# Will this change to a Trainium2 kernel pass its check?

The kernel runs 3 model parts in a row (nomic, lumina, bloom560) on the 8 cores of one Trainium2 chip. It is written with Tile and Bass and kept as a source tree under src/, which a build step joins into one file. The check builds it, runs it in the instruction-level simulator with the race detector on, and compares the outputs with a reference. The source before the change passes.

## The change

~~~diff
--- a/src/common/norm.py
+++ b/src/common/norm.py
@@ -1,4 +1,4 @@
-from src.common.names import ADD, EXP, LN, MUL, POW, SQUARE
+from src.common.names import ADD, EXP, IDENT, LN, MUL, POW, SQUARE
 class Norm:
     def __init__(self, k, x, c, sq, ln, r, nb, width, group, eps, banks):
         self.k, self.x, self.c, self.sq, self.ln, self.r = k, x, c, sq, ln, r
@@ -29,6 +29,19 @@
         self.deviations(ready)
         for b in range(0, self.nb, self.group):
             self.squares_of(b)
+    def apply(self, ready, gain, bias, out):
+        k, half, done = self.k, self.nb // 2, {}
+        k.act.wait(self.summed)
+        for b0 in (0, half):
+            c = self.c[:, b0 : b0 + half, :]
+            t = k.dve.do([ready], k.nc.vector.tensor_tensor, c, c, self.r.unsqueeze(1).to_broadcast([128, half, self.width]), MUL)
+            for b in range(b0, b0 + half):
+                scale, shift = gain[:, b : b + 1], bias[:, b : b + 1]
+                if b == b0:
+                    done[b] = k.act.do([t], k.nc.scalar.activation, out[:, b, :], self.c[:, b, :], IDENT, scale=scale, bias=shift)
+                else:
+                    done[b] = k.dve.do([t, self.summed], k.nc.vector.tensor_scalar, out[:, b, :], self.c[:, b, :], scale, shift, MUL, ADD)
+        return done
     def rstd_by_pool(self):
         k = self.k
         moved = k.free[self.banks[1]] = k.dve.do([self.squares], k.nc.vector.tensor_scalar, self.ln, self.var, 1.0 / (self.nb * 128), self.eps, MUL, ADD)
--- a/src/lumina/oproj.py
+++ b/src/lumina/oproj.py
@@ -36,8 +36,12 @@
             w.release(done)
         if o:
             norm.add(o - 1, xb[:, o - 1, :], cast)
-        ready = k.free[b] = dve.do([done], nc.vector.scalar_tensor_tensor, x[:, o, :], k.bank(b)[:, 0:OWN], gate[:, o : o + 1], xT[:, o % 6, :], MUL, ADD)
-        cast = act.do([ready], nc.scalar.copy, xb[:, o, :], x[:, o, :])
+        add = lambda out: dve.do([done], nc.vector.scalar_tensor_tensor, out, k.bank(b)[:, 0:OWN], gate[:, o : o + 1], xT[:, o % 6, :], MUL, ADD)
+        if o == KB - 1:
+            cast = add(xb[:, o, :])
+        ready = k.free[b] = add(x[:, o, :])
+        if o < KB - 1:
+            cast = act.do([ready], nc.scalar.copy, xb[:, o, :], x[:, o, :])
     norm.add(KB - 1, xb[:, KB - 1, :], cast)
     norm.center(ready)
     k.act.do([], nc.scalar.copy, k.at("b_x16")[:], x[:, 0:8, 0:16])
--- a/src/lumina/z.py
+++ b/src/lumina/z.py
@@ -10,7 +10,7 @@
     for b in range(6):
         norm.add(b, y0T[:, b], k.t["n_y0T"][b])
         if b % 3 == 2:
-            done = dve.do([k.t["n_y0T"][b]], nc.vector.tensor_copy, view(xT[:, b - 2 : b + 1, :]), y0T[:, b - 2 : b + 1])
+            done = dve.do([k.t["n_y0T"][i] for i in range(b - 2, b + 1)], nc.vector.tensor_copy, view(xT[:, b - 2 : b + 1, :]), y0T[:, b - 2 : b + 1])
     norm.center(done)
     fold.bias(k, 1)
     dve.wait(norm.rstd())
--- a/src/nomic/ffn.py
+++ b/src/nomic/ffn.py
@@ -1,5 +1,5 @@
 from src.common.linear import Weights, project
-from src.common.names import ADD, IDENT, MUL
+from src.common.names import ADD
 from src.common.norm import Norm
 from src.common.swiglu import SwiGLU
 from src.lumina import fold
@@ -11,6 +11,7 @@
     ffn = SwiGLU(k, "n", xb, k.t["n_xb"], Weights(k, "n_gate", 3, 2, 1024), Weights(k, "n_up", 3, 2, 1024), KB, FB, OWN, GROUP)
     for f in range(0, FB, GROUP):
         ffn.step(f)
+    nc.scalar.preload_act_table_set(k.EXP_LN)
     act.wait(pe.now)
     fold.take(k)
     w = Weights(k, "n_down", 3, 8, 256)
@@ -28,15 +29,14 @@
         if o:
             norm.add(o - 1, xb[:, o - 1, :], cast)
         fold.fold(k, o)
-        ready = k.free[b] = dve.do([done], nc.vector.scalar_tensor_tensor, x[:, o, :], k.bank(b)[:, 0:OWN], bias[:, o : o + 1], x[:, o, :], ADD, ADD)
-        cast = act.do([ready], nc.scalar.copy, xb[:, o, :], x[:, o, :])
+        add = lambda out: dve.do([done, k.t["n_res"]], nc.vector.scalar_tensor_tensor, out, k.bank(b)[:, 0:OWN], bias[:, o : o + 1], x[:, o, :], ADD, ADD)
+        if o == KB - 1:
+            cast = add(xb[:, o, :])
+        ready = k.free[b] = add(x[:, o, :])
+        if o < KB - 1:
+            cast = act.do([ready], nc.scalar.copy, xb[:, o, :], x[:, o, :])
     norm.add(KB - 1, xb[:, KB - 1, :], cast)
     norm.center(ready)
     fold.bias(k, 0)
-    dve.wait(norm.rstd())
-    y0T, gain, bias = k.at("n_y0T"), k.vec("nomic_g_m"), k.vec("nomic_b_m")
-    k.t["n_y0T"] = {}
-    for b in range(KB):
-        scaled = dve.tick(nc.vector.scalar_tensor_tensor(x[:, b, :], norm.c[:, b, :], gain[:, b : b + 1], norm.r, MUL, MUL))
-        k.t["n_y0T"][b] = act.do([scaled], nc.scalar.activation, y0T[:, b, :], x[:, b, :], IDENT, bias=bias[:, b : b + 1])
+    k.t["n_y0T"] = norm.apply(norm.rstd(), k.vec("nomic_g_m"), k.vec("nomic_b_m"), k.at("n_y0T"))
 
--- a/src/nomic/oproj.py
+++ b/src/nomic/oproj.py
@@ -1,5 +1,5 @@
 from src.common.linear import Weights, project
-from src.common.names import ADD, IDENT, MUL
+from src.common.names import ADD, MUL
 from src.common.norm import Norm
 from src.common.warm import warm
 from src.nomic.config import EPS, KB, OWN
@@ -19,16 +19,16 @@
             w.release(done)
         if o:
             norm.add(o - 1, xb[:, o - 1, :], cast)
+        if o == KB - 1:
+            cast = dve.do([done], nc.vector.tensor_tensor, xb[:, o, :], k.bank(b)[:, 0:OWN], ownT[:, o, :], ADD)
         ready = k.free[b] = dve.do([done], nc.vector.tensor_tensor, x[:, o, :], k.bank(b)[:, 0:OWN], ownT[:, o, :], ADD)
-        cast = act.do([ready], nc.scalar.copy, xb[:, o, :], x[:, o, :])
+        if o < KB - 1:
+            cast = act.do([ready], nc.scalar.copy, xb[:, o, :], x[:, o, :])
     norm.add(KB - 1, xb[:, KB - 1, :], cast)
     norm.center(ready)
     warm(k, 7, 4)
-    dve.wait(norm.rstd())
-    act.wait(norm.summed)
-    gain, bias = k.vec("nomic_g_a"), k.vec("nomic_b_a")
-    k.t["n_xb"] = {}
+    gain = k.vec("nomic_g_a")
+    k.t["n_xb"] = norm.apply(norm.rstd(), gain, k.vec("nomic_b_a"), xb)
     for b in range(KB):
-        scaled = dve.tick(nc.vector.scalar_tensor_tensor(x[:, b, :], norm.c[:, b, :], gain[:, b : b + 1], norm.r, MUL, MUL))
-        k.t["n_xb"][b] = act.do([scaled], nc.scalar.activation, xb[:, b, :], x[:, b, :], IDENT, bias=bias[:, b : b + 1])
+        k.t["n_res"] = k.pool.do([*k.t["n_xb"].values(), k.pool.now], nc.gpsimd.tensor_scalar, x[:, b, :], norm.c[:, b, :], gain[:, b : b + 1], None, MUL)
 
--- a/src/nomic/output.py
+++ b/src/nomic/output.py
@@ -6,7 +6,7 @@
     for h in range(2):
         b = 4 + h
         ps = k.bank(b, BF)[0:80, 0 : KB * 128].rearrange("p (b c) -> p b c", b=KB)
-        pe.wait(k.t["n_y0T"][KB - 1], k.free[b])
+        pe.wait(*k.t["n_y0T"].values(), k.free[b])
         for i in range(KB):
             inst = nc.tensor.transpose(ps[:, i, :], y0T[:, i, 80 * h : 80 * h + 80], k.ident)
         done = pe.tick(inst)
--- a/src/schedule.py
+++ b/src/schedule.py
@@ -35,18 +35,18 @@
         mod.product(k, 5)
     ex.send("mod", k.at("l_own")[:])
     with section(k, "nomic_tail"):
+        k.nc.scalar.preload_act_table_set(k.EXP_LN)
         heads.clear_max(k)
         l_inputs.tables(k)
         warm(k, 7, 2)
         oproj.run(k)
         ffn.run(k)
-        k.nc.scalar.preload_act_table_set(k.EXP_LN)
         z.run(k)
     ex.send("z", k.at("l_z")[:].rearrange("p b c -> p (b c)"))
     with section(k, "nomic_rows"):
         fold.split_bias(k)
         output.run(k)
-        warm(k, 5, 4)
+        warm(k, 5, 12)
     store_own_y0(k)
 def lumina(k, ex):
     with section(k, "lumina_qkv"):
~~~

## Review

The diff adds Norm.apply in src/common/norm.py, which scales norm.c in place on the vector engine and splits the affine step over two engines. How do self.c, self.r, self.summed and rstd get written and ticked in the lines around that hunk, and what does rstd return?

~~~text
$ cat -n src/common/norm.py | sed -n '1,70p'
1	from src.common.names import ADD, EXP, LN, MUL, POW, SQUARE
2	class Norm:
3	    def __init__(self, k, x, c, sq, ln, r, nb, width, group, eps, banks):
4	        self.k, self.x, self.c, self.sq, self.ln, self.r = k, x, c, sq, ln, r
5	        self.nb, self.width, self.group, self.eps = nb, width, group, eps
6	        self.banks = banks
7	        self.sum, self.var = (k.bank(b)[:, 0:width] for b in banks)
8	    def add(self, b, xb, ticket):
9	        k = self.k
10	        k.pe.wait(ticket, k.free[self.banks[0]] if b == 0 else None)
11	        inst = k.nc.tensor.matmul(self.sum, k.ones, xb, start=b == 0, stop=b == self.nb - 1)
12	        self.summed = k.pe.tick(inst)
13	    def deviations(self, ready):
14	        k, n, g = self.k, self.nb * 128, self.group
15	        k.dve.wait(ready, self.summed)
16	        self.centered, self.squared = {}, {}
17	        for b in range(0, self.nb, g):
18	            mean = self.sum.unsqueeze(1).to_broadcast([128, g, self.width])
19	            self.centered[b] = k.dve.tick(k.nc.vector.scalar_tensor_tensor(self.c[:, b : b + g, :], mean, -1.0 / n, self.x[:, b : b + g, :], MUL, ADD))
20	            self.squared[b] = k.act.do([self.centered[b]], k.nc.scalar.activation, self.sq[:, b : b + g, :], self.c[:, b : b + g, :], SQUARE)
21	        k.free[self.banks[0]] = self.centered[b]
22	    def squares_of(self, b):
23	        k = self.k
24	        k.pe.wait(self.squared[b], k.free[self.banks[1]] if b == 0 else None)
25	        for i in range(b, b + self.group):
26	            inst = k.nc.tensor.matmul(self.var, k.ones, self.sq[:, i, :], start=i == 0, stop=i == self.nb - 1)
27	        self.squares = k.pe.tick(inst)
28	    def center(self, ready):
29	        self.deviations(ready)
30	        for b in range(0, self.nb, self.group):
31	            self.squares_of(b)
32	    def rstd_by_pool(self):
33	        k = self.k
34	        moved = k.free[self.banks[1]] = k.dve.do([self.squares], k.nc.vector.tensor_scalar, self.ln, self.var, 1.0 / (self.nb * 128), self.eps, MUL, ADD)
35	        return k.pool.do([moved, k.pool.now], k.nc.gpsimd.tensor_tensor, self.r, self.ln, k.at("eps")[:, 2:3].to_broadcast([128, self.width]), POW)
36	    def rstd(self):
37	        k = self.k
38	        k.act.wait(self.squares)
39	        done = k.act.tick(k.nc.scalar.activation(self.ln, self.var, LN, scale=1.0 / (self.nb * 128), bias=k.eps[self.eps]))
40	        k.free[self.banks[1]] = done
41	        k.act.wait(done)
42	        return k.act.tick(k.nc.scalar.activation(self.r, self.ln, EXP, scale=-0.5))
~~~

Lines 36-42 show rstd returning the scalar-engine tick of the EXP write of self.r, and line 19 shows self.c written on dve. The new calls in Norm.apply and the pool residual go through k.dve.do, k.act.do and k.pool.do, so what do do, wait, tick and now mean in src/common/lanes.py, a likely home given its directory, and how are the semaphores counted?

~~~text
$ cat -n src/common/lanes.py | sed -n '1,60p'
1	class Lane:
2	    def __init__(self, tc, engine, name):
3	        self.engine, self.name = engine, name
4	        self.sem, self.count, self.seen = tc.alloc_semaphore(name), 0, {}
5	    def tick(self, inst):
6	        inst.then_inc(self.sem, 1)
7	        self.count += 1
8	        return self, self.count
9	    def wait(self, *tickets):
10	        for ticket in tickets:
11	            source, count = ticket or (self, 0)
12	            if self.seen.get(source.name, 0) < count:
13	                self.engine.wait_ge(source.sem, count)
14	                self.seen[source.name] = count
15	    def do(self, tickets, call, *args, **kw):
16	        self.wait(*tickets)
17	        return self.tick(call(*args, **kw))
18	    @property
19	    def now(self):
20	        return self, self.count
21	class Load:
22	    def __init__(self, tc, name):
23	        self.sem, self.name, self.count = tc.alloc_semaphore(name), name, 0
24	    def tick(self, inst):
25	        inst.then_inc(self.sem, 16)
26	        self.count += 16
27	        return self, self.count
~~~

The printed lines answer it: do waits, issues and adds one to a per-engine semaphore, and wait skips a ticket whose count the lane already saw. The diff's schedule hunk keeps heads.clear_max ahead of oproj.run, and its new pool chain counts on k.pool. Which lines of src/ use pool, gpsimd, clear_max, n_res or EXP_LN?

~~~text
$ grep -rnE 'gpsimd|pool|clear_max|n_res|EXP_LN|act_table' src
src/bloom/norm.py:14:    r = n.rstd_by_pool()
src/bloom/setup.py:9:    nc, pool, bias = k.nc, k.pool, k.at("b_bias")
src/bloom/setup.py:10:    k.t["b_dist"] = pool.do([pool.now], nc.gpsimd.iota, bias[:].rearrange("p (j n) -> p j n", j=4), [[-1, 4], [-4, 128]], base=S, channel_multiplier=0, allow_small_or_imprecise_dtypes=True)
src/bloom/setup.py:11:    k.t["b_zero"] = pool.do([pool.now], nc.gpsimd.memset, k.at("b_qbd")[:], 0.0)
src/schedule.py:38:        heads.clear_max(k)
src/schedule.py:43:        k.nc.scalar.preload_act_table_set(k.EXP_LN)
src/schedule.py:72:        k.nc.scalar.preload_act_table_set(k.EXP_TANH)
src/schedule.py:98:        k.section.finish(k.pool, [k.at("b_part0")], k.dve.now)
src/schedule.py:142:            k.section.finish(k.pool, [k.at(sent)], k.dve.now)
src/common/norm.py:32:    def rstd_by_pool(self):
src/common/norm.py:35:        return k.pool.do([moved, k.pool.now], k.nc.gpsimd.tensor_tensor, self.r, self.ln, k.at("eps")[:, 2:3].to_broadcast([128, self.width]), POW)
src/common/section.py:18:    k.section, lane = s, by = Section(k), by or k.pool
src/common/section.py:21:        lane.wait(k.pe.now, k.act.now, k.dve.now, k.pool.now)
src/common/core.py:7:    EXP_LN, EXP_TANH = "natural_log_exp_and_others", "exp_and_others"
src/common/core.py:12:        self.pe, self.act, self.dve, self.pool, self.sp = (
src/common/core.py:13:            Lane(tc, e, n) for e, n in ((nc.tensor, "pe"), (nc.scalar, "act"), (nc.vector, "dve"), (nc.gpsimd, "pool"), (nc.sync, "sp"))
src/common/consts.py:14:    nc, pool = k.nc, k.pool
src/common/consts.py:16:    zero = pool.tick(nc.gpsimd.memset(ident, 0.0))
src/common/consts.py:17:    pool.tick(nc.gpsimd.memset(k.at("ones")[:], 1.0))
src/common/consts.py:19:        pool.tick(nc.gpsimd.memset(k.at("eps")[:, i : i + 1], eps))
src/common/consts.py:20:    pool.wait(zero)
src/common/consts.py:21:    k.t["const"] = pool.tick(nc.gpsimd.affine_select(out=ident, in_=ident, compare_op=mybir.AluOpType.not_equal, fill=1.0, base=0, pattern=[[-1, 128]], channel_multiplier=1))
src/common/consts.py:28:        k.t["cond" if lane is cond else "rows"] = lane.tick(k.nc.gpsimd.dma_start(k.at("rows")[first : first + n, :], src.rearrange("(n p) -> n p", p=128)))
src/common/heads.py:2:    nc, dve, pool = k.nc, k.dve, k.pool
src/common/heads.py:5:    pool.do([zeroed, pool.now], nc.gpsimd.memset, k.at("kT")[64:65, :, :], 1.0)
src/common/heads.py:6:    k.t["ones"] = pool.do([pool.now], nc.gpsimd.memset, k.at("v")[:, :, :, 64:65], 1.0)
src/common/heads.py:8:def clear_max(k):
src/common/heads.py:9:    k.t["zeroed"] = k.pool.do([k.pe.now, k.pool.now], k.nc.gpsimd.memset, k.at("qT")[64:65, :, :], 0.0)
src/nomic/plan.py:13:        attn["n_pT0"].at, ("n_res", (128, KB, OWN), F32), ("n_ln", (128, OWN), F32), ("n_r", (128, OWN), F32), ("n_y0T", (128, KB, OWN), BF),
src/nomic/ffn.py:10:    x, xb = k.at("n_res"), k.at("n_xb")
src/nomic/oproj.py:8:    recv, ownT, x, xb = k.at("n_recv"), k.at("n_ownT"), k.at("n_res"), k.at("n_xb")
src/lumina/mod.py:4:    nc.scalar.preload_act_table_set(k.EXP_TANH)
src/lumina/fold.py:4:    pool, nc = k.pool, k.nc
src/lumina/fold.py:6:        pool.do([pool.now], nc.gpsimd.memset, k.at(name)[:], 0.0)
src/lumina/fold.py:8:        k.t["l_ones"] = pool.do([pool.now], nc.gpsimd.memset, k.at("l_ones")[row : row + 1, :], 1.0)
src/lumina/ffn.py:58:    k.section.finish(k.pool, [k.at(f"l_part{q % 2}")], act.now)
src/lumina/qkv.py:24:    nc, act, dve, pool, i = k.nc, k.act, k.dve, k.pool, t % 2
src/lumina/qkv.py:34:    k.t[f"l_rot{t}"] = k.t[f"l_rs_free{i}"] = pool.do(
src/lumina/qkv.py:35:        [done, scale, k.t.get(f"l_rot_free{i}"), pool.now], nc.gpsimd.tensor_tensor, rot[:], a[:], rs[:].unsqueeze(2).to_broadcast([128, 6, 64]), MUL)
~~~

The grep lists the pool writers and shows n_res placed at src/nomic/plan.py:13, relative to n_pT0. Hazards so far: norm.c, x and xb sharing bytes with a live tile, lost waits on n_y0T, PSUM banks freed early, activation-table order. Where do n_res, n_c, n_xb and n_y0T lie in the plan, and which tiles share their bytes?

~~~text
$ cat -n src/nomic/plan.py | sed -n '1,45p'
1	from src.common.arena import end, pack
2	from src.common.names import BF, F32
3	from src.common.stream import matrix
4	from src.nomic.config import FB, KB, KT, OWN, QT
5	def work(at):
6	    keep = pack(at, ("n_own", (80, 2, 768), BF), ("n_ownT", (128, KB, OWN), BF))
7	    front = pack(
8	        end(keep), ("n_cos", (128, KT, 32), BF), ("n_sin", (128, KT, 2, 32), BF), ("n_sinr", (128, KT, 32), BF), *((f"n_{n}{i}", (128, 6, 64), BF) for i in range(2) for n in ("raw", "rb", "rot")),
9	        ("n_xT", (128, KB, KT * 128), BF), ("n_x0", (128, 5, 768), BF), ("n_x1", (128, 5, 768), BF),
10	    )
11	    attn = pack(end(keep), ("n_mix", (128, QT, 192), BF), ("n_send", (96, 8, OWN), BF), ("n_pT0", (128, KT, 384), BF), ("n_pT1", (128, KT, 384), BF))
12	    tail = pack(
13	        attn["n_pT0"].at, ("n_res", (128, KB, OWN), F32), ("n_ln", (128, OWN), F32), ("n_r", (128, OWN), F32), ("n_y0T", (128, KB, OWN), BF),
14	        ("n_c", (128, KB, OWN), F32), ("n_sq", (128, KB, OWN), BF), ("n_xb", (128, KB, OWN), BF),
15	        ("n_hid", (128, FB, OWN), BF), *((f"n_{n}{i}", (128, 3, OWN), F32) for i in range(2) for n in ("tanh", "silu")),
16	        ("n_y0", (80, 2, 768), BF),
17	    )
18	    return {**keep, **front, **attn, **tail}
19	def loads(ins):
20	    ffn = []
21	    for c in range(3):
22	        for n in ("gate", "up"):
23	            ffn += matrix(f"n_{n}", ins[f"nomic_w_{n}"][:, c * 1024 : c * 1024 + 1024], 2, 1024)
24	    return matrix("n_o", ins["nomic_w_o"], 8, 256, 96), ffn + matrix("n_down", ins["nomic_w_down"], 8, 256)
~~~

The grep showed pool work in several files and n_res placed in src/nomic/plan.py. The diff makes src/nomic/oproj.py issue the pool residual from norm.c after Norm.apply. Which tiles does that file hand to Norm as c, sq, ln and r, which banks does it give, and does any line there order the xb reads?

~~~text
$ cat -n src/nomic/oproj.py | sed -n '1,40p'
1	from src.common.linear import Weights, project
2	from src.common.names import ADD, IDENT, MUL
3	from src.common.norm import Norm
4	from src.common.warm import warm
5	from src.nomic.config import EPS, KB, OWN
6	def run(k):
7	    nc, pe, act, dve = k.nc, k.pe, k.act, k.dve
8	    recv, ownT, x, xb = k.at("n_recv"), k.at("n_ownT"), k.at("n_res"), k.at("n_xb")
9	    w = Weights(k, "n_o", 1, 8, 256)
10	    rhs = lambda i: recv[:, i // 2 :: 4, (i % 2) * 80 : (i % 2) * 80 + 80]
11	    norm = Norm(k, x, k.at("n_c"), k.at("n_sq"), k.at("n_ln")[:], k.at("n_r")[:], KB, OWN, 2, EPS, (2, 3))
12	    for o in range(KB):
13	        if o % 2 == 0:
14	            w.take()
15	        b = o % 2
16	        pe.wait(k.free[b])
17	        done = pe.tick(project(k, k.bank(b)[:, 0:OWN], w, o % 2 * 128, rhs, 8))
18	        if o % 2:
19	            w.release(done)
20	        if o:
21	            norm.add(o - 1, xb[:, o - 1, :], cast)
22	        ready = k.free[b] = dve.do([done], nc.vector.tensor_tensor, x[:, o, :], k.bank(b)[:, 0:OWN], ownT[:, o, :], ADD)
23	        cast = act.do([ready], nc.scalar.copy, xb[:, o, :], x[:, o, :])
24	    norm.add(KB - 1, xb[:, KB - 1, :], cast)
25	    norm.center(ready)
26	    warm(k, 7, 4)
27	    dve.wait(norm.rstd())
28	    act.wait(norm.summed)
29	    gain, bias = k.vec("nomic_g_a"), k.vec("nomic_b_a")
30	    k.t["n_xb"] = {}
31	    for b in range(KB):
32	        scaled = dve.tick(nc.vector.scalar_tensor_tensor(x[:, b, :], norm.c[:, b, :], gain[:, b : b + 1], norm.r, MUL, MUL))
33	        k.t["n_xb"][b] = act.do([scaled], nc.scalar.activation, xb[:, b, :], x[:, b, :], IDENT, bias=bias[:, b : b + 1])
~~~

The grep showed n_res and n_xb taken at src/nomic/ffn.py:10, beside the diff's doubled add on the residual. Which tiles does that file pass to its own Norm, and where does the code take gate, up and down weights and the bias?

~~~text
$ cat -n src/nomic/ffn.py | sed -n '1,45p'
1	from src.common.linear import Weights, project
2	from src.common.names import ADD, IDENT, MUL
3	from src.common.norm import Norm
4	from src.common.swiglu import SwiGLU
5	from src.lumina import fold
6	from src.nomic.config import EPS, FB, KB, OWN
7	GROUP = 3
8	def run(k):
9	    nc, pe, act, dve = k.nc, k.pe, k.act, k.dve
10	    x, xb = k.at("n_res"), k.at("n_xb")
11	    ffn = SwiGLU(k, "n", xb, k.t["n_xb"], Weights(k, "n_gate", 3, 2, 1024), Weights(k, "n_up", 3, 2, 1024), KB, FB, OWN, GROUP)
12	    for f in range(0, FB, GROUP):
13	        ffn.step(f)
14	    act.wait(pe.now)
15	    fold.take(k)
16	    w = Weights(k, "n_down", 3, 8, 256)
17	    bias = k.vec("nomic_b_a")
18	    norm = Norm(k, x, k.at("n_c"), k.at("n_sq"), k.at("n_ln")[:], k.at("n_r")[:], KB, OWN, 2, EPS, (2, 3))
19	    pe.wait(*ffn.done.values())
20	    for o in range(KB):
21	        if o % 2 == 0:
22	            w.take()
23	        b = o % 2
24	        pe.wait(k.free[b])
25	        done = pe.tick(project(k, k.bank(b)[:, 0:OWN], w, o % 2 * 128, lambda i: ffn.hid[:, i, :], FB))
26	        if o % 2:
27	            w.release(done)
28	        if o:
29	            norm.add(o - 1, xb[:, o - 1, :], cast)
30	        fold.fold(k, o)
31	        ready = k.free[b] = dve.do([done], nc.vector.scalar_tensor_tensor, x[:, o, :], k.bank(b)[:, 0:OWN], bias[:, o : o + 1], x[:, o, :], ADD, ADD)
32	        cast = act.do([ready], nc.scalar.copy, xb[:, o, :], x[:, o, :])
33	    norm.add(KB - 1, xb[:, KB - 1, :], cast)
34	    norm.center(ready)
35	    fold.bias(k, 0)
36	    dve.wait(norm.rstd())
37	    y0T, gain, bias = k.at("n_y0T"), k.vec("nomic_g_m"), k.vec("nomic_b_m")
38	    k.t["n_y0T"] = {}
39	    for b in range(KB):
40	        scaled = dve.tick(nc.vector.scalar_tensor_tensor(x[:, b, :], norm.c[:, b, :], gain[:, b : b + 1], norm.r, MUL, MUL))
41	        k.t["n_y0T"][b] = act.do([scaled], nc.scalar.activation, y0T[:, b, :], x[:, b, :], IDENT, bias=bias[:, b : b + 1])
~~~

Lines 12-16 of the plan place n_res, n_c, n_xb, n_hid and n_y0T side by side in one pack, so they do not overlap; oproj and ffn share n_c and n_r. src/nomic/ffn.py:11 hands k.t["n_xb"] to SwiGLU, and its entries now tick on two engines. Does SwiGLU wait for each entry of that dict before reading xb?

~~~text
$ cat -n src/common/swiglu.py | sed -n '1,60p'
1	from src.common.linear import project
2	from src.common.names import ADD, MUL, TANH
3	class SwiGLU:
4	    def __init__(self, k, prefix, x, ready, gate, up, nk, nf, width, group):
5	        self.k, self.x, self.ready, self.gate, self.up = k, x, ready, gate, up
6	        self.nk, self.nf, self.width, self.group = nk, nf, width, group
7	        self.hid = k.at(f"{prefix}_hid")
8	        self.tanh, self.silu = ([k.at(f"{prefix}_{n}{i}") for i in range(2)] for n in ("tanh", "silu"))
9	        self.done, self.tanh_free, self.silu_free = {}, {}, {}
10	    def step(self, f):
11	        k, nc, i = self.k, self.k.nc, f // self.group % 2
12	        g, w = min(self.group, self.nf - f), self.width
13	        ps = [k.bank(b + i)[:, 0 : g * w].rearrange("p (n c) -> p n c", n=g) for b in (4, 6)]
14	        done = []
15	        for j, (weights, bank) in enumerate(((self.gate, 4 + i), (self.up, 6 + i))):
16	            k.pe.wait(k.free[bank])
17	            for n in range(g):
18	                c = (f + n) * 128
19	                if c % weights.cc == 0:
20	                    weights.take()
21	                if f == 0 and n == 0 and j == 0:
22	                    for b in range(self.nk):
23	                        k.pe.wait(self.ready[b])
24	                        inst = nc.tensor.matmul(ps[j][:, n, :], weights.at(b, 0), self.x[:, b, :], start=b == 0, stop=b == self.nk - 1)
25	                else:
26	                    inst = project(k, ps[j][:, n, :], weights, c % weights.cc, lambda b: self.x[:, b, :], self.nk)
27	                if (c + 128) % weights.cc == 0:
28	                    weights.release(k.pe.tick(inst))
29	                    inst = None
30	            done.append(k.pe.tick(inst) if inst is not None else k.pe.now)
31	        tanh, silu = self.tanh[i][:, 0:g, :], self.silu[i][:, 0:g, :]
32	        k.act.wait(done[0], self.tanh_free.get(i))
33	        t = k.act.tick(nc.scalar.activation(tanh, ps[0], TANH, scale=0.5))
34	        k.dve.wait(t)
35	        s = k.dve.tick(nc.vector.scalar_tensor_tensor(silu, tanh, 1.0, ps[0], ADD, MUL))
36	        self.tanh_free[i] = k.free[4 + i] = s
37	        k.dve.wait(s, done[1])
38	        self.done[f] = k.free[6 + i] = k.dve.tick(nc.vector.scalar_tensor_tensor(self.hid[:, f : f + g, :], silu, 0.5, ps[1], MUL, MUL))
~~~

SwiGLU waits for every block at lines 22-23 and for no other first read, so the ffn sees complete xb, which closes that hazard. Norm.apply now lets act read norm.c late, while the changed z.py writes xT on dve behind n_y0T tickets of both act and dve. Where are the lumina tiles placed against the nomic tail, who else reads n_y0T, and what does warm write?

~~~text
$ grep -rnE 'y0T|n_y0|\("l_[a-zA-Z0-9]+", \(|work\(|def warm|pack\(|k\.ones, |xT\b' src
src/bloom/plan.py:7:        **pack(at, ("b_kT", (128, 16, 4, 128), BF)),
src/bloom/plan.py:8:        **pack(
src/bloom/plan.py:13:def work(at):
src/bloom/plan.py:15:    return pack(
src/schedule.py:50:    store_own_y0(k)
src/schedule.py:54:    ex.send_to_first("y0", k.at("n_y0")[:].rearrange("p h c -> p (h c)"), lambda: store_y0(k, ex))
src/schedule.py:156:def store_own_y0(k):
src/schedule.py:157:    out, y0 = k.outs[0], k.at("n_y0")
src/common/norm.py:11:        inst = k.nc.tensor.matmul(self.sum, k.ones, xb, start=b == 0, stop=b == self.nb - 1)
src/common/norm.py:26:            inst = k.nc.tensor.matmul(self.var, k.ones, self.sq[:, i, :], start=i == 0, stop=i == self.nb - 1)
src/common/warm.py:1:def warm(k, bank, n):
src/common/warm.py:5:        inst = k.nc.tensor.matmul(k.bank(bank), k.ones, rhs, start=True, stop=True)
src/common/arena.py:11:def pack(at, *rows):
src/common/plan.py:10:    const = pack(0, ("ident", (128, 128), BF), ("ones", (128, 128), BF), ("rows", (128, 128), BF), ("table", (128, 128), F32), ("eps", (128, 3), F32))
src/common/plan.py:14:    over = pack(end(kept), ("l_sum0", received[0], BF), ("l_sum4", received[4], BF), ("l_rows0", (PARTS[0][1], 1536), BF))
src/common/plan.py:15:    recv1 = pack(end(folded), ("l_zs", (128, 8, 768), BF), ("n_recv", (96, 8, 160), BF))
src/common/plan.py:16:    recv2 = pack(
src/common/plan.py:17:        end(folded), *((n, (128, 8, 128), BF) for n in ("b_x16s", "b_px", "b_parts")), ("b_every", (128, 8, 16), BF), ("l_mix", (128, 8, 192), BF),
src/common/plan.py:20:    heads = pack(
src/common/plan.py:24:    ring = pack(SLAB - SLOTS * 4096, *((f"ring{i}", (128, 2048), BF) for i in range(SLOTS)))
src/common/plan.py:25:    first = nomic.work(end(heads))
src/common/plan.py:27:    second = lumina.work(heads["qT"].at, end(heads))
src/common/plan.py:29:    third = {**bloom.work(end(low))}
src/common/plan.py:30:    sum1 = pack(end(third), ("l_sum1", received[1], BF))
src/common/plan.py:31:    h = pack(ring[f"ring{KEPT.stop}"].at, ("l_recv", (128, 8, 192), BF), *((f"l_h2_{q}", shape, BF) for q, shape in received.items()))
src/nomic/output.py:5:    y0T, y0 = k.at("n_y0T"), k.at("n_y0")
src/nomic/output.py:9:        pe.wait(k.t["n_y0T"][KB - 1], k.free[b])
src/nomic/output.py:11:            inst = nc.tensor.transpose(ps[:, i, :], y0T[:, i, 80 * h : 80 * h + 80], k.ident)
src/nomic/plan.py:5:def work(at):
src/nomic/plan.py:6:    keep = pack(at, ("n_own", (80, 2, 768), BF), ("n_ownT", (128, KB, OWN), BF))
src/nomic/plan.py:7:    front = pack(
src/nomic/plan.py:9:        ("n_xT", (128, KB, KT * 128), BF), ("n_x0", (128, 5, 768), BF), ("n_x1", (128, 5, 768), BF),
src/nomic/plan.py:11:    attn = pack(end(keep), ("n_mix", (128, QT, 192), BF), ("n_send", (96, 8, OWN), BF), ("n_pT0", (128, KT, 384), BF), ("n_pT1", (128, KT, 384), BF))
src/nomic/plan.py:12:    tail = pack(
src/nomic/plan.py:13:        attn["n_pT0"].at, ("n_res", (128, KB, OWN), F32), ("n_ln", (128, OWN), F32), ("n_r", (128, OWN), F32), ("n_y0T", (128, KB, OWN), BF),
src/nomic/plan.py:16:        ("n_y0", (80, 2, 768), BF),
src/nomic/ffn.py:37:    y0T, gain, bias = k.at("n_y0T"), k.vec("nomic_g_m"), k.vec("nomic_b_m")
src/nomic/ffn.py:38:    k.t["n_y0T"] = {}
src/nomic/ffn.py:41:        k.t["n_y0T"][b] = act.do([scaled], nc.scalar.activation, y0T[:, b, :], x[:, b, :], IDENT, bias=bias[:, b : b + 1])
src/nomic/attend.py:5:    finish = lambda t0, t1, ready: pack(k, range(t0, t1), ready)
(68 lines in all)
~~~

The grep showed warm writing a whole bank at src/common/warm.py:5, and src/common/plan.py:25-27 placing lumina tiles from the address of qT while nomic tiles begin after heads, so the two may overlap. Its list was cut at 40 lines. What does warm read, and what do section and free hold?

~~~text
$ grep -rnE 'pack\(|, BF\)|F32\)|rhs|warm|work\(|range\(n\)|clear_max|memset|lane\.|section|self\.free|def (bank|vec|at|finish)|KEPT|heads' src/common
src/common/warm.py:1:def warm(k, bank, n):
src/common/warm.py:2:    rhs = k.ones.unsqueeze(1).to_broadcast([128, 4, 128])
src/common/warm.py:4:    for _ in range(n):
src/common/warm.py:5:        inst = k.nc.tensor.matmul(k.bank(bank), k.ones, rhs, start=True, stop=True)
src/common/section.py:6:        if lane.name not in self.k.marks:
src/common/section.py:7:            self.k.marks[lane.name] = self.k.tc.alloc_semaphore(f"mark_{lane.name}")
src/common/section.py:8:        sem = self.k.marks[lane.name]
src/common/section.py:10:        lane.engine.nop().then_inc(sem, 1)
src/common/section.py:13:    def finish(self, lane, tensors, *tickets):
src/common/section.py:14:        lane.wait(*tickets)
src/common/section.py:17:def section(k, name, by=None):
src/common/section.py:18:    k.section, lane = s, by = Section(k), by or k.pool
src/common/section.py:21:        lane.wait(k.pe.now, k.act.now, k.dve.now, k.pool.now)
src/common/arena.py:11:def pack(at, *rows):
src/common/arena.py:24:        self.psum = [nc.alloc_psum_tensor(f"banks{i}", [128, 1024], F32) for i in range(0, 8, 2)]
src/common/arena.py:26:    def at(self, name):
src/common/arena.py:31:    def bank(self, i, dtype=F32, n=1):
src/common/core.py:4:from src.common.plan import KEPT, ONCE, SLOTS
src/common/core.py:11:        self.marks, self.section = {}, None
src/common/core.py:16:        self.at, self.bank, self.free = self.arena.at, self.arena.bank, self.arena.bank_free
src/common/core.py:17:        self.stream = Stream(self, SLOTS, KEPT, ONCE)
src/common/core.py:28:    def vec(self, name):
src/common/stream.py:15:        self.free = [(i, None) for i in range(slots)]
src/common/stream.py:32:            self.free.append((i, ticket))
src/common/stream.py:44:                slots = list(self.free)
src/common/stream.py:46:                slots = [s for s in self.free if s[0] in self.once]
src/common/stream.py:48:                slots = [s for s in self.free if s[0] in self.kept or s[0] >= self.slots]
src/common/stream.py:53:            self.free.remove(slots[0])
src/common/stream.py:55:            lane.wait(ticket)
src/common/stream.py:60:                self.ready[i] = self.sems[self.slot[i]].tick(lane.engine.dma_start(dst, src))
src/common/stream.py:68:                lane.wait(self.ready[i])
src/common/stream.py:73:            self.free.append((slot, ticket))
src/common/attn.py:2:from src.common.warm import warm
src/common/attn.py:10:        self.bank, self.free = k.bank, k.free
src/common/attn.py:23:                pe.wait(self.free[bank])
src/common/attn.py:26:                self.free[bank] = dve.tick(self.nc.vector.tensor_reduce(part[:, t - t0, j : j + 1], self.bank(bank)[:, 0:w], X, MAX))
src/common/attn.py:35:        pe.wait(self.free[bank], self.maxed[i])
src/common/attn.py:40:        self.free[bank] = self.rows = act.tick(self.nc.scalar.copy(self.b["qT"][64:65, h, t0 * 128 : t1 * 128], self.bank(bank)[64:65, 0 : (t1 - t0) * 128]))
src/common/attn.py:47:        pe.wait(self.free[bank])
src/common/attn.py:50:        self.exped[i] = self.free[bank] = act.tick(self.nc.scalar.activation(self.b["pT"][i % 2][:, b, 0:w], self.bank(bank)[:, 0:w], EXP, scale=0.125))
(81 lines in all)
~~~

warm at src/common/warm.py:2-5 reads k.ones broadcast and repeats one bank's matmul n times, so 12 instead of 4 changes that loop's length. src/common/plan.py:27 placed lumina tiles from qT's address and end(heads). Which lumina tiles does src/lumina/plan.py put there, and which overlap n_c or n_res?

~~~text
$ cat -n src/lumina/plan.py | sed -n '1,50p'
1	from src.common.arena import pack
2	from src.common.names import BF, F32
3	from src.common.stream import matrix
4	from src.lumina.config import KB, KT, MOST, OWN, PARTS
5	def persist(at):
6	    return pack(
7	        at, ("l_cond", (128, 2, 12), F32), ("l_c12", (128, 12), BF), ("l_own", (128, 9), F32), ("l_mod", (128, 8, 9), F32), ("l_scale", (128, 2, 12), F32),
8	        ("l_shift", (128, 12), BF), ("l_xT", (128, 6, OWN), BF), ("l_ln", (128, OWN), F32), ("l_r", (128, OWN), F32),
9	    )
10	def folded(at):
11	    return pack(at, ("l_w", (128, 6, 576), BF), ("l_wt", (128, 576), F32), ("l_bias", (128, 576), BF), ("l_ones", (128, 128), BF))
12	def tables(at):
13	    return pack(at, ("l_cos", (128, KT, 32), BF), ("l_sin", (128, KT, 32), BF), ("l_gain", (128, 2, 64), BF), ("l_tabs", (128, 2, 2, KT, 64), BF))
14	def work(heads, at):
15	    front = pack(
16	        at, ("l_c6", (128, 6, OWN), F32), ("l_sq6", (128, 6, OWN), BF), ("l_z", (128, 6, OWN), BF),
17	        *((f"l_{n}{i}", s, t) for i in range(2) for n, s, t in (
18	            ("raw", (128, 6, 64), BF), ("ra", (128, 6, 64), BF), ("rb", (128, 6, 64), BF), ("rot", (128, 6, 64), BF),
19	            ("sqh", (128, 6, 64), BF), ("ss", (128, 6), F32), ("lnh", (128, 6), F32), ("rs", (128, 6), F32))),
20	    )
21	    attn = pack(at, ("l_pT0", (128, KT, 512), BF), ("l_pT1", (128, KT, 512), BF), ("b_keys", (128, 16, 2, 4, 64), BF))
22	    tail = pack(
23	        heads, ("l_res", (128, KB, OWN), F32), *((f"l_h{q}", (128, KB, n), BF) for q, (_, n) in enumerate(PARTS)), ("l_c", (128, KB, OWN), F32),
24	        *((f"l_{n}{i}", (128, 256), F32) for i in range(2) for n in ("tanh", "silu")), *((f"l_hid{i}", (128, 4, 256), BF) for i in range(2)),
25	    )
26	    over = {**pack(tail["l_tanh0"].at, ("l_mT", (128, KB, OWN), BF), ("l_sq", (128, KB, OWN), BF)), **pack(tail["l_h0"].at, ("l_xb", (128, KB, OWN), BF))}
27	    assert tail["l_hid1"].end <= attn["b_keys"].at and tail["l_res"].end <= at
28	    down = pack(attn["b_keys"].at, *((f"l_part{i}", (128, 8 * KB * MOST), BF) for i in range(2)))
29	    last = pack(tail["l_c"].at, *((f"l_{n}{i}", (128, KB, MOST), t) for n, t in (("y", F32), ("yT", BF)) for i in range(2)))
30	    sums = pack(tail["l_hid1"].end, ("l_s", (128, 4, KB * MOST), F32))
31	    return {**front, **attn, **tail, **over, **down, **last, **sums}
32	def loads_mod(ins):
33	    w = ins["lumina_w_mod"]
34	    return [("l_wmod", (128, 4, 384), [(0, w[u * 512 : u * 512 + 512, c * 384 : c * 384 + 384])]) for c in range(3) for u in range(3)]
35	def loads(ins):
36	    qkv = []
37	    for u in range(4):
38	        rows = slice(u * 384, u * 384 + 384)
39	        qkv.append(("l_qkv", (128, 3, 576), [(192 * i, ins[f"lumina_w_{n}"][rows, :]) for i, n in enumerate("kqv")]))
40	    ffn = [unit for n in ("gate", "up", "down") for unit in matrix(f"l_{n}", ins[f"lumina_w_{n}"], 4, 512)]
41	    return qkv, matrix("l_o", ins["lumina_w_o"], 4, 512), ffn
~~~

src/lumina/plan.py:14-20 starts l_c6, l_sq6 and l_z at the address nomic tiles start from; l_xT, l_ln and l_r sit in persist. One open hazard is order within dve: in ffn the bf16 add reads x[:, 5] and the next add overwrites it with no wait between. What does docs/ say of overlapping accesses on one engine and of race detection?

~~~text
$ grep -rnE '[Ss]ame[- ]engine|[Rr]ace detect|in program order|in-order|WAR\b|pipelin.*(write|read)|[Rr]ace' docs
(library or docs, not printed)
~~~

The order of the back-to-back adds stays open. The diff's src/lumina/z.py hunk widens the wait on n_y0T, whose ticks now come from both act and dve. Which reads of y0T stand in z.py, which tickets guard them, and which tiles does its Norm overwrite?

~~~text
$ cat -n src/lumina/z.py | sed -n '1,40p'
1	from src.common.names import MUL
2	from src.common.norm import Norm
3	from src.lumina import fold
4	from src.lumina.config import EPS, OWN
5	def run(k):
6	    nc, dve = k.nc, k.dve
7	    view = lambda ap: ap.rearrange("p b (h j) -> p b h j", h=2)
8	    y0T, xT = view(k.at("n_y0T")[:])[:, :, :, 0:64], k.at("l_xT")
9	    norm = Norm(k, xT, k.at("l_c6"), k.at("l_sq6"), k.at("l_ln")[:], k.at("l_r")[:], 6, OWN, 3, EPS, (0, 1))
10	    for b in range(6):
11	        norm.add(b, y0T[:, b], k.t["n_y0T"][b])
12	        if b % 3 == 2:
13	            done = dve.do([k.t["n_y0T"][b]], nc.vector.tensor_copy, view(xT[:, b - 2 : b + 1, :]), y0T[:, b - 2 : b + 1])
14	    norm.center(done)
15	    fold.bias(k, 1)
16	    dve.wait(norm.rstd())
17	    for b in (0, 3):
18	        dve.tick(nc.vector.tensor_tensor(k.at("l_z")[:, b : b + 3, :], norm.c[:, b : b + 3, :], norm.r.unsqueeze(1).to_broadcast([128, 3, OWN]), MUL))
~~~

z.py reads y0T twice: line 11 waits per block and line 13, as changed, on three blocks; its Norm overwrites l_c6 and l_sq6, not n_c. Their 6*128*(4+2) bytes plus l_z's 6*128*2 end 6144 bytes after the shared base; n_res starts beyond 3072+1920+2560. Dve order for the doubled add stays unproved. Does the changed kernel pass?

## Verdict

1. The change scales norm.c in place, splits the affine step between act and dve, moves the nomic residual to pool, and writes the last bf16 block from PSUM on dve.
2. Before, dve scaled into x and act wrote each output. Now rstd's EXP tick orders the in-place write after act's SQUARE reads (norm.py:20, 36-42); both consumers wait on t and summed, which guards xb.
3. SwiGLU waits on each n_xb block (swiglu.py:22-23). z.py:11 waits per block, the changed copy on three blocks, and output on all values, so alternating engines lose no wait.
4. Pool waits on all n_xb tickets before reading c and overwriting x, and on pool.now (lanes.py:5-20). The ffn add waits on the last n_res ticket, which also protects c until its next overwrite.
5. Placement: l_c6, l_sq6 and l_z end 6144 bytes after the base; n_res starts beyond 7552 (nomic/plan.py:6-16, lumina/plan.py:14-16). l_xT is in persist.
6. The last block's bank is freed by the second add, after both PSUM reads; for the other blocks the single add frees it. In lumina oproj, center makes act wait past ready before b_x16.
7. Heaviest risk, still open: in ffn the second add overwrites x[:, 5] after the first reads it, on dve without a wait. The table moves likely affect time alone; fold's pool calls were not opened. Likely passes.

Forecast: passes.

## The check

~~~text
tile_stack_nomic_lumina_bloom560.py: 45 modules, 1743 lines
Relative error of output 0 in the simulator: 3.199e-03
Relative error of output 1 in the simulator: 3.838e-03
Relative error of output 2 in the simulator: 6.000e-03
1 passed
~~~

## What the pass rests on

The check passed all three outputs. The candidate on which most rests is the k.t["n_res"] wait in the changed add of src/nomic/ffn.py, because x is now written by pool and read by dve. fold.take and fold.fold run between the two, and fold.py:4-8 uses pool. Do they make dve wait on a later pool tick as well?

~~~text
$ cat -n src/lumina/fold.py | sed -n '1,55p'
1	from src.common.names import ADD, MUL, SUB
2	from src.lumina.mod import mod
3	def fill(k):
4	    pool, nc = k.pool, k.nc
5	    for name in ("l_ones", "l_bias"):
6	        pool.do([pool.now], nc.gpsimd.memset, k.at(name)[:], 0.0)
7	    for row in (0, 32):
8	        k.t["l_ones"] = pool.do([pool.now], nc.gpsimd.memset, k.at("l_ones")[row : row + 1, :], 1.0)
9	def take(k):
10	    nc, dve = k.nc, k.dve
11	    for i, j in enumerate((1, 4)):
12	        dve.do([], nc.vector.tensor_scalar, k.at("l_scale")[:, i, :], mod(k, j), 1.0, None, ADD)
13	    k.t["l_shift"] = dve.do([], nc.vector.tensor_copy, k.at("l_shift")[:], mod(k, 0))
14	    k.t["l_units"] = [k.stream.take("l_qkv", dve, k.pe) for _ in range(4)]
15	def block(k, b):
16	    return k.t["l_units"][b // 3][:, b % 3, :]
17	def fold(k, b):
18	    nc, dve, s, t, out = k.nc, k.dve, k.at("l_scale")[:, 0, :], k.at("l_wt"), k.at("l_w")[:, b, :]
19	    hi = dve.do([k.t["l_shift"], k.t.get("l_w")], nc.vector.tensor_scalar, t[:], block(k, 6 + b), s[:, 6 + b : 7 + b], None, MUL)
20	    lo, scale = block(k, b), s[:, b : b + 1]
21	    for two in range(2):
22	        to, low, high = halves(out[:, 0:384], "two i"), halves(lo[:, 0:384], "i two"), halves(t[:, 0:384], "i two")
23	        dve.do([hi], nc.vector.scalar_tensor_tensor, to[:, :, two, :], low[:, :, two, :], scale, high[:, :, two, :], MUL, ADD)
24	    k.t["l_w"] = dve.do([], nc.vector.scalar_tensor_tensor, out[:, 384:576], lo[:, 384:576], scale, t[:, 384:576], MUL, ADD)
25	def halves(ap, order):
26	    return ap.rearrange(f"p (h {order}) -> p h two i", two=2, i=32)
27	HALVES = ((0, 384), (384, 576))
28	def bias(k, n):
29	    nc, pe, (c0, c1) = k.nc, k.pe, HALVES[n]
30	    pe.wait(k.t["l_shift"], k.free[6 + n])
31	    for b in range(12):
32	        inst = nc.tensor.matmul(k.bank(6 + n)[0:1, 0 : c1 - c0], k.at("l_shift")[:, b : b + 1], block(k, b)[:, c0:c1], start=b == 0, stop=b == 11)
33	    k.t["l_bias"] = pe.tick(inst)
34	def split_bias(k):
35	    nc, act, dve, done = k.nc, k.act, k.dve, k.t["l_bias"]
36	    for unit in k.t["l_units"]:
37	        k.stream.release(unit, done)
38	    for n, (c0, c1) in enumerate(HALVES):
39	        ps = k.bank(6 + n)[0:1, 0 : c1 - c0]
40	        high, low = (k.at("l_bias")[r : r + 1, c0:c1] for r in (0, 32))
41	        if n == 0:
42	            ps, high, low = halves(ps, "i two"), halves(high, "two i"), halves(low, "two i")
43	        done_high = act.do([done, k.t["l_ones"]], nc.scalar.copy, high, ps)
44	        k.free[6 + n] = k.t["l_bias"] = dve.do([done_high], nc.vector.tensor_tensor, low, ps, high, SUB)
~~~

fold.take and fold.fold issue on dve and name no pool ticket: lines 12-24 wait on l_shift, l_w and hi, all dve ticks, besides stream units. The earlier listing of pool in src/ shows no stream line. Does dropping the n_res ticket from the ffn add leave the pool write of x unordered with its dve read?

In src/nomic/ffn.py the ticket k.t["n_res"] makes dve wait for the last pool tensor_scalar of src/nomic/oproj.py, which writes the residual into x and reads norm.c. The ticket done comes from pe, whose chain through xb starts before the pool work and does not include it. Without the ticket, the dve add reads and overwrites x, and later the deviations overwrite norm.c, with nothing ordering them after pool. The race detector should report the tile n_res between pool and dve.

~~~diff
--- a/src/nomic/ffn.py
+++ b/src/nomic/ffn.py
@@ -29,7 +29,7 @@
         if o:
             norm.add(o - 1, xb[:, o - 1, :], cast)
         fold.fold(k, o)
-        add = lambda out: dve.do([done, k.t["n_res"]], nc.vector.scalar_tensor_tensor, out, k.bank(b)[:, 0:OWN], bias[:, o : o + 1], x[:, o, :], ADD, ADD)
+        add = lambda out: dve.do([done], nc.vector.scalar_tensor_tensor, out, k.bank(b)[:, 0:OWN], bias[:, o : o + 1], x[:, o, :], ADD, ADD)
         if o == KB - 1:
             cast = add(xb[:, o, :])
         ready = k.free[b] = add(x[:, o, :])
~~~

Data race: the race detector likely raises RaceCondition on n_res, between the gpsimd tensor_scalar write in src/nomic/oproj.py and the vector scalar_tensor_tensor in src/nomic/ffn.py.

~~~text
tile_stack_nomic_lumina_bloom560.py: 45 modules, 1743 lines
E   concourse.bass_interp.WorkerRaceCondition: Worker process crashed during simulation: 1 (exit code 1), 4 (exit code 1), 6 (exit code 1)
E   Worker 1 raised bass_rust.RaceCondition: Single-core race (core 0)
E   READ(timed_kernel/n_res_1580) without proper synchronization with prior op WRITE(timed_kernel/n_res_1580) which is Pool instruction #35, but this READ is only synchronized with Pool instructions through #32.
E   Prior Instruction I-1731 :  PL TensorScalarPtr wait:S[pool]>=13 out=[dt.float32@timed_kernel/n_res_1580_set:[[960, 128], [1, 160]]] in=[dt.float32@timed_kernel/n_c_1582_set:[[960, 128], [1, 160]], dt.float32@timed_kernel/table_672_set+12:[[128, 128], [1, 1]]] op0=AluOpType.mult reverse0=False op1=AluOpType.bypass reverse1=False apply_transpose=False is_tensor_scalar_addr=False is_scalar_tensor_tensor=False is_tensor_tensor_scan=False negate_second_output=False  update:S[pool]++1 layer=timed_kernel
E   Current Instruction I-2190 : DVE TensorScalarPtr wait:S[pe]>=224 out=[dt.float32@timed_kernel/n_res_1580_set:[[960, 128], [1, 160]]] in=[dt.float32@banks0_set:[[1024, 128], [1, 160]], dt.float32@timed_kernel/table_672_set+18:[[128, 128], [1, 1]], dt.float32@timed_kernel/n_res_1580_set:[[960, 128], [1, 160]]] op0=AluOpType.add reverse0=False op1=AluOpType.add reverse1=False apply_transpose=False is_tensor_scalar_addr=False is_scalar_tensor_tensor=True is_tensor_tensor_scan=False negate_second_output=False  update:S[dve]++1 layer=timed_kernel
E   Prior WRITE AP: PhysicalAccessPattern(ap=[[960, 128], [1, 160]], offset=0, dtype=dt.float32, dynamic_ap_info=None, memref='timed_kernel/n_res_1580', memsetref='timed_kernel/n_res_1580_set', shape_register=None, bass_ap=None)
E   Current READ AP: PhysicalAccessPattern(ap=[[960, 128], [1, 160]], offset=0, dtype=dt.float32, dynamic_ap_info=None, memref='timed_kernel/n_res_1580', memsetref='timed_kernel/n_res_1580_set', shape_register=None, bass_ap=None)
E   Shadow view of prior WRITE:939
E   Shadow view of current READ:939
E   Prior Instruction Traceback:
E     File "test_sim_stack_nomic_lumina_bloom560.py", line 1161, in test_tile_stack_nomic_lumina_bloom560
E       _rtest()
E     File "test_sim_stack_nomic_lumina_bloom560.py", line 867, in test_tile_stack_nomic_lumina_bloom560
E       _ret = tile_stack_nomic_lumina_bloom560_kernel(tc, ins, outs)
E     File "src/main.py:8, in tile_stack_nomic_lumina_bloom560_kernel
E       schedule__run(tc, ins, outs)
E     File "src/schedule.py:176, in schedule__run
E       schedule__nomic(k, ex)
E     File "src/schedule.py:42, in schedule__nomic
E       nomic_oproj__run(k)
E     File "src/nomic/oproj.py:33, in nomic_oproj__run
E       k.t["n_res"] = k.pool.do([*k.t["n_xb"].values(), k.pool.now], nc.gpsimd.tensor_scalar, x[:, b, :], norm.c[:, b, :], gain[:, b : b + 1], None, common_names__MUL)
E     File "src/common/lanes.py:17, in do
E       return self.tick(call(*args, **kw))
E   Current Instruction Traceback:
E     File "test_sim_stack_nomic_lumina_bloom560.py", line 1161, in test_tile_stack_nomic_lumina_bloom560
E       _rtest()
E     File "test_sim_stack_nomic_lumina_bloom560.py", line 867, in test_tile_stack_nomic_lumina_bloom560
E       _ret = tile_stack_nomic_lumina_bloom560_kernel(tc, ins, outs)
E     File "src/main.py:8, in tile_stack_nomic_lumina_bloom560_kernel
E       schedule__run(tc, ins, outs)
E     File "src/schedule.py:176, in schedule__run
E       schedule__nomic(k, ex)
E     File "src/schedule.py:43, in schedule__nomic
E       nomic_ffn__run(k)
E     File "src/nomic/ffn.py:35, in nomic_ffn__run
E       ready = k.free[b] = add(x[:, o, :])
E     File "src/nomic/ffn.py:32, in <lambda>
E       add = lambda out: dve.do([done], nc.vector.scalar_tensor_tensor, out, k.bank(b)[:, 0:nomic_config__OWN], bias[:, o : o + 1], x[:, o, :], common_names__ADD, common_names__ADD)
E     File "src/common/lanes.py:17, in do
E       return self.tick(call(*args, **kw))
E   caused by RuntimeError: in instruction I-2190: OpDebugInfo(OpDebugInfoData { op_name: None, tensorizer_id: None, filename: Some("tile_stack_nomic_lumina_bloom560.py"), lineno: Some(61), bass_funcname: Some("common_lanes__Lane.do"), kernel_name: Some("test_tile_stack_nomic_lumina_bloom560:timed_kernel"), 
E   (The other workers' errors are in this exception's `raised`, and on stderr.)
1 failed
~~~

## Why

In the changed kernel, pool writes the residual into n_res in src/nomic/oproj.py, and dve reads it in the add of src/nomic/ffn.py. The ticket done comes from pe, which waits for the n_xb blocks; those do not follow the pool writes. With k.t["n_res"] in that add the check passed; without it the race detector raised RaceCondition: dve's read of n_res was synchronized with pool only through #32, while the write was #35. The runs do not isolate the in-place scaling of n_c, the wider waits on n_y0T or the two successive dve adds on the last block.

In the changed kernel, the ffn add on n_res held where its waits reached the preceding pool writes of n_res directly, and raced where they did not.

Read before the verdict: src/common/norm.py:1-70, src/common/lanes.py:1-60, src/nomic/plan.py:1-45, src/nomic/oproj.py:1-40, src/nomic/ffn.py:1-45, src/common/swiglu.py:1-60, src/lumina/plan.py:1-50, src/lumina/z.py:1-40.
